# Will this change to a Trainium2 kernel pass its check?

The kernel runs 3 model parts in a row (gpt2xl, stablelm, starcoder3) on the 8 cores of one Trainium2 chip. It is written with Tile and Bass and kept as a source tree under src/, which a build step joins into one file. The check builds it, runs it in the instruction-level simulator with the race detector on, and compares the outputs with a reference. The source before the change passes.

## The change

~~~diff
--- a/src/common/consts.py
+++ b/src/common/consts.py
@@ -36,5 +36,7 @@
     nc.gpsimd.memset(stage, 1.0)
     nc.gpsimd.affine_select(stage, stage, [[-16, 8], [-1, 16]], ALU.is_equal, 0.0, base=0, channel_multiplier=1)
     nc.vector.memset(m.pick, 0.0)
-    nc.vector.tensor_reduce(m.pick[:, 32:48], stage.rearrange("p r a -> p a r"), mybir.AxisListType.X, ALU.max)
+    nc.vector.tensor_reduce(m.pick[:, 48:64], stage.rearrange("p r a -> p a r"), mybir.AxisListType.X, ALU.max)
+def rows_of(m, first, n):
+    return m.pick[:, 48 - first:48 - first + n]
 
--- a/src/common/norm.py
+++ b/src/common/norm.py
@@ -16,10 +16,10 @@
     s.last(m.dve, st, mv)
     return mark
 def scales(m, s, mv, eps, mark):
-    g, n = m.nc.gpsimd, mv.shape[0]
+    g, lo, n = m.nc.gpsimd, mv.start_partition(), mv.shape[0]
     m.pool.wait(mark)
     m.pool.wait(m.pool.tick(g.tensor_scalar(mv[:, 1:2], mv[:, 1:2], eps, None, ALU.add)))
-    m.pool.wait(m.pool.tick(g.tensor_tensor(mv[:, 2:3], mv[:, 1:2], m.minus_half[0:n, :], ALU.pow)))
+    m.pool.wait(m.pool.tick(g.tensor_tensor(mv[:, 2:3], mv[:, 1:2], m.minus_half[lo:lo + n, :], ALU.pow)))
     mark = m.pool.tick(g.tensor_scalar(mv[:, 3:4], mv[:, 0:1], mv[:, 2:3], -1.0, ALU.mult, ALU.mult))
     s.last(m.pool, mv, m.minus_half)
     return mark
--- a/src/common/tables.py
+++ b/src/common/tables.py
@@ -7,12 +7,12 @@
     m.ones = p("ones", "K", 768, [128, 128])
     m.cols1 = p("cols1", "K", 1024, [128, 64], F32)
     m.cols2 = p("cols2", "K", 1280, [128, 80], F32)
-    m.pick = p("pick", "K", 1600, [128, 80])
+    m.pick = p("pick", "K", 4032, [128, 112])
     m.minus_half = p("minus_half", "K", 1792, [128, 1], F32)
     m.warm = p("warm", "K", 2304, [128, 1], F32)
-    m.stage2 = p("stage2", "K", 4032, [80, 128])
+    m.stage2 = p("stage2", "H", 768, [80, 128])
     m.silu_free = [(), ()]
-    m.y0all = [m.nc.dram_tensor(f"y0all{h}", [8, 48, 1600], BF16)[:, :, :] for h in range(2)]
+    m.y0all = [m.nc.dram_tensor(f"y0all{n}", [8, rows, 1600], BF16)[:, :, :] for n, rows in enumerate((32, 64))]
     m.y1all = m.nc.dram_tensor("y1all", [8, 32, 2048], BF16)[:, :, :]
     m.y2all = m.nc.dram_tensor("y2all", [24, 3072], BF16)[:, :]
 
--- a/src/gpt2xl/config.py
+++ b/src/gpt2xl/config.py
@@ -6,7 +6,9 @@
 FF = 800
 FT = 7
 CHUNKS = [(n * 400, 400) for n in range(4)]
-HALVES = [(0, 48), (64, 112)]
+ROWS = 96
+def place(b):
+    return (b - 2) % 6
 def krows(k):
     return min(128, D - 128 * k)
 def frows(f):
--- a/src/gpt2xl/down.py
+++ b/src/gpt2xl/down.py
@@ -1,7 +1,7 @@
 from src.common import flip
 from src.gpt2xl import config as c
 def run(m, s, b, banks):
-    nc, at, hid = m.nc, 128 * (b % 3), m.hid[b // 3]
+    nc, at, hid = m.nc, 128 * (c.place(b) % 3), m.hid[c.place(b) // 3]
     for n, (a, size) in enumerate(c.CHUNKS):
         m.pe.wait(*banks[n].freed)
         for f in range(6):
--- a/src/gpt2xl/exchanges.py
+++ b/src/gpt2xl/exchanges.py
@@ -1,20 +1,22 @@
 from src.gpt2xl import config as c
 def scatter_mix(m, x, half):
-    lo, hi = c.HALVES[half]
-    x.scatter(m.mixown[lo:hi, :, :], m.mix[half][:, :, 0:192], "R (S a) i f -> S (i a) R f")
-    x.scatter(m.mix24[lo:hi, :, :], m.mix[half][:, :, 192:256], "R (S a) i f -> S (i a) R f")
+    for blocks in ((0, 2), (2, 3)) if not half else ((0, 3),):
+        lo = 16 * c.place(3 * half + blocks[0])
+        hi = lo + 16 * (blocks[1] - blocks[0])
+        src = m.mix[half][:, blocks[0]:blocks[1], :]
+        x.scatter(m.mixown[lo:hi, :, :], src[:, :, 0:192], "R (S a) i f -> S (i a) R f")
+        x.scatter(m.mix24[lo:hi, :, :], src[:, :, 192:256], "R (S a) i f -> S (i a) R f")
 def gather_h2(m, x):
     for h in range(2):
-        x.gather(m.h2T[h].rearrange("p r k t -> p r (k t)"), m.h2own[h].rearrange("p k t -> p (k t)"), "R p f -> S p R f")
+        x.gather(m.h2T[h].rearrange("p r k t -> p r (k t)"), m.h2own[:, h].rearrange("p k t -> p (k t)"), "R p f -> S p R f")
 def scatter_part(m, x, b):
     x.scatter(m.recv[b], m.part[b], "R (S a) n -> S (R a) n")
-def send_y0(m, x, half):
-    lo, hi = c.HALVES[half]
-    x.to_rank0(m.y0all[half], lambda rank: m.y0all[half][rank, :, :], m.y0[lo:hi, :])
-    m.nc.sync.dma_start(m.y0all[half][0, :, :], m.y0[lo:hi, :])
-def store_y0(m, half):
-    for i in range(3):
-        at = 384 * half + 128 * i
-        m.nc.sync.dma_start(m.outs[0][at:at + 128, :].rearrange("(r a) n -> r a n", r=8), m.y0all[half][:, 16 * i:16 * i + 16, :],
-                            cond=m.pid == 0)
+def send_y0(m, x, n):
+    lo, hi = ((64, 96), (0, 64))[n]
+    x.to_rank0(m.y0all[n], lambda rank: m.y0all[n][rank, :, :], m.y0[lo:hi, :])
+    m.nc.sync.dma_start(m.y0all[n][0, :, :], m.y0[lo:hi, :])
+def store_y0(m, n):
+    for i, b in enumerate(((0, 1), (2, 3, 4, 5))[n]):
+        m.nc.sync.dma_start(m.outs[0][128 * b:128 * b + 128, :].rearrange("(r a) n -> r a n", r=8),
+                            m.y0all[n][:, 16 * i:16 * i + 16, :], cond=m.pid == 0, max_dma_last_dim=1600)
 
--- a/src/gpt2xl/finish.py
+++ b/src/gpt2xl/finish.py
@@ -1,18 +1,19 @@
 from concourse import mybir
 from src.common import gemm
+from src.common.consts import rows_of
 from src.gpt2xl import config as c
 ALU = mybir.AluOpType
-def run(m, s, half, banks, chunks, after=None):
-    lo, hi = c.HALVES[half]
-    for n, (a, size) in enumerate(chunks):
-        bank = banks[n % len(banks)]
-        ps = bank.f32[lo:hi, 0:size]
-        pairs = [(m.pick[:, 32 - 16 * i:80 - 16 * i], m.recv[3 * half + i][:, a:a + size]) for i in range(3)]
+def run(m, s, blocks, banks, chunks, after=None):
+    lo, n = 16 * c.place(blocks[0]), 16 * len(blocks)
+    for i, (a, size) in enumerate(chunks):
+        bank = banks[i % len(banks)]
+        ps = bank.f32[lo:lo + n, 0:size]
+        pairs = [(rows_of(m, 16 * j, n), m.recv[b][:, a:a + size]) for j, b in enumerate(blocks)]
         m.dve.wait(gemm.chain(m, s, ps, bank, pairs))
-        mark = m.dve.tick(m.nc.vector.tensor_tensor(m.y0[lo:hi, a:a + size], ps, m.xres[lo:hi, a:a + size], ALU.add))
+        mark = m.dve.tick(m.nc.vector.tensor_tensor(m.y0[lo:lo + n, a:a + size], ps, m.xres[lo:lo + n, a:a + size], ALU.add))
         bank.freed = (mark,)
         s.last(m.dve, bank.f32, m.xres, m.y0)
         if after:
-            mark = after(n, a, size, mark)
+            mark = after(i, a, size, mark)
     return mark
 
--- a/src/gpt2xl/loads.py
+++ b/src/gpt2xl/loads.py
@@ -16,9 +16,9 @@
 def owned(m, s):
     parts = []
     for b in range(c.BLOCKS):
-        lo = 16 * (b % 3) + 64 * (b // 3)
+        lo = 16 * c.place(b)
         parts.append((m.xown[lo:lo + 16, :], m.ins["gpt2xl_x"][bass.ds(m.pid * 16 + 128 * b, 16), :]))
-    return m.stream.load(s, m.xown, parts), m.stream.load(s, m.rowb, [(m.rowb, m.ins["gpt2xl_b_o"][None, :].partition_broadcast(112))])
+    return m.stream.load(s, m.xown, parts), m.stream.load(s, m.rowb, [(m.rowb, m.ins["gpt2xl_b_o"][None, :].partition_broadcast(96))])
 def bias_down(m, s):
-    return m.stream.load(s, m.rowd, [(m.rowd, m.ins["gpt2xl_b_down"][None, :].partition_broadcast(112))])
+    return m.stream.load(s, m.rowd, [(m.rowd, m.ins["gpt2xl_b_down"][None, :].partition_broadcast(96))])
 
--- a/src/gpt2xl/norm2.py
+++ b/src/gpt2xl/norm2.py
@@ -5,20 +5,18 @@
 ALU = mybir.AluOpType
 CUT = 900
 def run(m, s, stats_mark, banks):
-    st, mv = m.st[0][0:112, :, :], m.mv[0][0:112, :]
+    st, mv = m.st[0][0:c.ROWS, :, :], m.mv[0][0:c.ROWS, :]
     mark = norm.aggregate(m, s, st, mv, 4, stats_mark)
     mark = norm.scales(m, s, mv, c.EPS, mark)
     ready = [norm.centred(m, s, line, m.xhat2[:, a:b], m.xres[:, a:b], mv, mark)
              for line, a, b in ((m.dve, 0, CUT), (m.act, CUT, c.D))]
     m.pool.wait(mark)
-    pad = [m.pool.tick(m.nc.gpsimd.memset(t[64:128, 12, :], 0.0)) for t in m.h2own]
-    s.last(m.pool, *m.h2own)
-    tiles = [(128 * k, c.krows(k)) for k in range(c.KT)]
+    pad = m.pool.tick(m.nc.gpsimd.memset(m.h2own[64:128, :, 12, :], 0.0))
+    s.last(m.pool, m.h2own)
     gains, biases = columns(m, 30, 43)
-    for h, (lo, hi) in enumerate(c.HALVES):
-        ps = flip.transposes(m, s, m.xhat2[lo:hi, :], tiles, banks[2 * h:2 * h + 2], 9, *ready)
-        dst = lambda k, t=m.h2own[h]: t[0:c.krows(k), k, :]
-        flip.scaled(m, s, ps, dst, gains, biases, *pad)
+    ps = flip.transposes(m, s, m.xhat2, [(128 * k, c.krows(k)) for k in range(c.KT)], banks, 9, *ready)
+    ps = [(t.rearrange("p (h t) -> p h t", h=2), mark, bank) for t, mark, bank in ps]
+    flip.scaled(m, s, ps, lambda k: m.h2own[0:c.krows(k), :, k, :], gains, biases, pad)
     return ready
 def with_bias(m, s, loaded, ready):
     m.pool.settle()
--- a/src/gpt2xl/plan.py
+++ b/src/gpt2xl/plan.py
@@ -10,26 +10,26 @@
     m.xhat = [p(f"centred{i}", "F", 3072 + 3200 * i, [128, c.D]) for i in range(3)]
     m.PT = [p(f"PT{i}", "F", 7680 + 4608 * i, [128, 6, c.HALF]) for i in range(2)]
     m.mix = [p(f"mix{h}", "F", 16896 + 1536 * h, [128, 3, 256]) for h in range(2)]
-    m.mixown = p("mixown", "F", 0, [112, 8, 192])
-    m.mix24 = p("mix24", "F", 3072, [112, 8, 64])
-    m.mixT = p("mixT", "F", 4096, [128, c.KT, 112])
-    m.xhat2 = p("xhat2", "F", 7680, [112, c.D])
-    m.h2own = [p(f"h2own{h}", "F", 10880 + 1248 * h, [128, c.KT, 48]) for h in range(2)]
+    m.mixown = p("mixown", "F", 0, [96, 8, 192])
+    m.mix24 = p("mix24", "F", 3072, [96, 8, 64])
+    m.mixT = p("mixT", "F", 4096, [128, c.KT, 96])
+    m.xhat2 = p("xhat2", "F", 7680, [96, c.D])
+    m.h2own = p("h2own", "F", 10880, [128, 2, c.KT, 48])
     m.part = [p(f"part{b}", "F", 3200 * b, [128, c.D]) for b in range(c.BLOCKS)]
     m.QT = [p(f"QT{h}", "G", 3072 * h, [128, c.SLOTS, c.HALF]) for h in range(2)]
     m.KTr = [p(f"KTr{h}", "G", 6144 + 3072 * h, [128, c.SLOTS, c.HALF]) for h in range(2)]
     m.V = p("V", "G", 12288, [128, c.BLOCKS, c.SLOTS, 65])
     m.hid = [p(f"hid{h}", "G", 5376 * h, [128, c.FT, c.HALF]) for h in range(2)]
-    m.y0 = p("y0own", "G", 10752, [112, c.D])
-    m.xres = p("xres", "H", 0, [112, c.D], F32)
+    m.y0 = p("y0own", "G", 10752, [96, c.D])
+    m.xres = p("xres", "H", 0, [96, c.D], F32)
     m.wo = p("wo", "A", 0, [128, c.KT, c.D])
     m.wup = p("wup", "B", 0, [128, c.KT, c.FF])
     m.wdn = p("wdn", "B", 20800, [128, 6, c.D])
     m.wdn6 = p("wdn6", "B", 40000, [128, 400])
     m.wup6 = p("wup6", "F", 13408, [128, c.KT, 128])
-    m.xown = p("xown", "D", 0, [112, c.D])
-    m.rowb = p("rowb", "D", 3200, [112, c.D])
-    m.rowd = p("rowd", "G", 10752, [112, c.D])
+    m.xown = p("xown", "D", 0, [96, c.D])
+    m.rowb = p("rowb", "D", 3200, [96, c.D])
+    m.rowd = p("rowd", "G", 10752, [96, c.D])
     m.stage1 = p("stage1", "H", 0, [26, 128])
     m.stage1b = p("stage1b", "H", 256, [4, 128])
     m.stage1c = p("stage1c", "H", 512, [33, 128])
--- a/src/gpt2xl/project.py
+++ b/src/gpt2xl/project.py
@@ -3,17 +3,12 @@
 from src.gpt2xl import config as c
 ALU = mybir.AluOpType
 def residual(m, s, free, loaded):
-    g = m.nc.gpsimd
     m.pool.settle()
-    m.pool.wait(free)
-    m.pool.wait(m.pool.tick(g.memset(m.xres[32:64, :], 0.0)), *loaded)
-    for lo, hi in c.HALVES:
-        m.pool.settle()
-        mark = m.pool.tick(g.tensor_tensor(m.xres[lo:hi, :], m.xown[lo:hi, :], m.rowb[lo:hi, :], ALU.add))
+    m.pool.wait(free, *loaded)
+    m.pool.tick(m.nc.gpsimd.tensor_tensor(m.xres, m.xown, m.rowb, ALU.add))
     s.last(m.pool, m.xres, m.xown, m.rowb)
-    return mark
 def turned(m, s, banks):
-    nc, n = m.nc, 112
+    nc, n = m.nc, c.ROWS
     pad = m.pool.tick(nc.gpsimd.memset(m.mixT[64:128, 12, :], 0.0))
     s.last(m.pool, m.mixT)
     flat = m.mixown.rearrange("p r f -> p (r f)")
@@ -29,14 +24,14 @@
     nc = m.nc
     for n, (a, size) in enumerate(c.CHUNKS):
         bank = banks[n]
-        ps = bank.f32[0:112, 0:size]
+        ps = bank.f32[0:c.ROWS, 0:size]
         pairs = [(m.mixT[:, k, :], m.wo[:, k, a:a + size]) for k in range(c.KT)]
         m.dve.wait(gemm.chain(m, s, ps, bank, pairs, *ready))
         mark = m.dve.tick(nc.vector.tensor_tensor(m.xres[:, a:a + size], ps, m.xres[:, a:a + size], ALU.add))
         bank.freed = (mark,)
         s.last(m.dve, bank.f32)
         m.dve.wait(mark)
-        mark = m.dve.tick(nc.vector.bn_stats(m.st[0][0:112, n, :], m.xres[:, a:a + size]))
+        mark = m.dve.tick(nc.vector.bn_stats(m.st[0][0:c.ROWS, n, :], m.xres[:, a:a + size]))
     s.last(m.dve, m.xres, m.st[0])
     return mark
 
--- a/src/schedule.py
+++ b/src/schedule.py
@@ -33,10 +33,6 @@
         rows = loads.owned(m, s)
         keys3.load(m, s, m.Kn, "k_past")
         weights(m, s, [(m.wg, "stablelm_w_gate"), (m.wu, "stablelm_w_up")])
-        for t in (m.mixown, m.mix24):
-            m.pool.tick(m.nc.gpsimd.memset(t[32:64, :, :], 0.0))
-        s.last(m.pool, m.mixown, m.mix24)
-        m.pool.settle()
         constants3.signed_sine(m, s)
         pads.later(m, s)
         staged = consts.turned(m, s, m.stage1c, m.cols1, 30, 33, m.bank[6])
@@ -70,51 +66,62 @@
     exchanges.scatter_part(m, x, b)
 def gpt2xl_down(m, x):
     low, high = m.bank[0:4], m.bank[4:8]
-    for b in range(4):
+    for b in range(3):
         block(m, x, b, (high, low)[b % 2])
     centred = {}
     def sums(s):
-        mark = finish.run(m, s, 0, high, c2.STATS, enter2.statistics(m, s))
+        mark = finish.run(m, s, (0, 1), low, c2.STATS, enter2.statistics(m, s))
         centred[0] = enter2.centre(m, s, mark)
-    block(m, x, 4, low, sums)
+    block(m, x, 3, low, sums)
     with section(m, "turn2") as s:
         enter2.turn(m, s, centred[0], m.bank[4])
     enter2.gather(m, x)
     enter3.gather_residual(m, x)
     exchanges.send_y0(m, x, 0)
-    block(m, x, 5, m.bank[5:8] + m.bank[0:1])
+    block(m, x, 4, high)
+    exchanges.store_y0(m, 0)
+    block(m, x, 5, low)
 def stablelm_up(m, x):
     with section(m, "hidden_a") as s:
-        for f in range(4):
-            hidden2.run(m, s, f, m.bank[1 + 2 * (f % 2):3 + 2 * (f % 2)])
+        for f in range(3):
+            hidden2.run(m, s, f, m.bank[4 + 2 * (f % 2):6 + 2 * (f % 2)])
             if not f:
-                after = m.pe.mark()
-                weights(m, s, [(m.w3[:, :, 0:384], "starcoder3_w_q"), (m.w3[:, :, 384:416], "starcoder3_w_k"), (m.w3[:, :, 416:448], "starcoder3_w_v")], after)
+                names = ((m.w3[:, :, 0:384], "w_q"), (m.w3[:, :, 384:416], "w_k"), (m.w3[:, :, 416:448], "w_v"))
+                weights(m, s, [(t, "starcoder3_" + name) for t, name in names], m.pe.mark())
                 m.stream.load(s, m.b3, [(m.b3[:, a:a + n], m.ins["starcoder3_" + name][None, :]) for a, name, n in ((0, "b_q", 384), (384, "b_k", 32), (416, "b_v", 32))])
                 m.stream.load(s, m.bo3, [(m.bo3, m.ins["starcoder3_b_o"][None, :])])
     with section(m, "finish_b") as s:
-        finish.run(m, s, 1, m.bank[5:8], c1.CHUNKS)
+        finish.run(m, s, (2, 3, 4, 5), m.bank[0:4], c1.CHUNKS)
     exchanges.send_y0(m, x, 1)
-    exchanges.store_y0(m, 0)
     with section(m, "hidden_b") as s:
-        for f in range(4, c2.FT):
-            hidden2.run(m, s, f, m.bank[1 + 2 * (f % 2):3 + 2 * (f % 2)])
+        for f in range(3, c2.FT):
+            hidden2.run(m, s, f, m.bank[4 + 2 * (f % 2):6 + 2 * (f % 2)])
         down2.pad(m, s)
 def stablelm_down(m, x):
-    with section(m, "down2_0") as s:
-        weights(m, s, [(m.wo3, "starcoder3_w_o")])
-        down2.run(m, s, 0, m.bank[4:8])
-    enter3.gather_parts(m, x)
-    with section(m, "down2_1") as s:
-        down2.run(m, s, 1, m.bank[0:4])
-    down2.scatter(m, x)
+    for n in range(4):
+        with section(m, f"down2_{n}") as s:
+            if not n:
+                weights(m, s, [(m.wo3, "starcoder3_w_o")])
+            down2.chunk(m, s, 0, n, m.bank[n])
+        enter3.gather_parts(m, x, n)
+    down2.scatter(m, x, 0)
+    with section(m, "rows3") as s:
+        for n in range(2):
+            down2.chunk(m, s, 1, n, m.bank[4 + n])
+        mark = enter3.rows(m, s, m.bank[0:4])
+        m.sp.wait(mark)
+        ready = enter3.centre(m, s, mark)
+        for n in range(2, 4):
+            down2.chunk(m, s, 1, n, m.bank[4 + n])
+    exchanges.store_y0(m, 1)
+    return ready
 def starcoder3(m, x):
-    with section(m, "enter3") as s:
-        mark = enter3.rows(m, s, m.bank[4:8])
-        ready = enter3.centre(m, s, mark)
+    ready = stablelm_down(m, x)
+    with section(m, "project3") as s:
         h3 = enter3.turn(m, s, ready, m.bank[0])
         project3.run(m, s, h3, m.bank[1])
     project3.scatter(m, x)
+    down2.scatter(m, x, 1)
     with section(m, "finish2") as s:
         down2.finish(m, s, m.bank[2:6])
     down2.send(m, x)
@@ -122,13 +129,12 @@
         ready = rotary3.run(m, s, m.bank[0])
         past, new = m.bank[1:3], m.bank[3]
         views, marks = scores3.raw(m, s, ready, past, new)
+        m.sp.wait(marks[1])
         mark = scores3.minus_max(m, s, views, marks, new, past, m.bank[0])
         marks = scores3.exponentials(m, s, views, mark, new, past)
-        m.sp.wait(marks[0])
         values3.run(m, s, marks, m.bank[4], m.bank[5])
+    down2.store(m)
     values3.gather(m, x)
-    exchanges.store_y0(m, 1)
-    down2.store(m)
     with section(m, "output3") as s:
         output3.run(m, s, m.bank[6])
     output3.send(m, x)
@@ -141,7 +147,7 @@
 def run(m):
     prologue(m)
     gpt2xl_attention(m)
-    phase(m, 6, [m.mixown, m.mix24, *m.h2T], gpt2xl_middle)
+    phase(m, 8, [m.mixown, m.mix24, *m.h2T], gpt2xl_middle)
     phase(m, 11, [*m.recv, m.h1T, m.y0odd, *m.y0all], gpt2xl_down, stablelm_up)
-    phase(m, 10, [m.p16, m.p8, *m.recv2, m.q72, m.kn, m.vn, m.mixall, m.y1all, m.y2all], stablelm_down, starcoder3)
+    phase(m, 19, [*m.p16, *m.p8, *m.recv2, m.q72, m.kn, m.vn, m.mixall, m.y1all, m.y2all], starcoder3)
 
--- a/src/stablelm/down.py
+++ b/src/stablelm/down.py
@@ -1,36 +1,40 @@
 from concourse import mybir
 from src.common import flip, gemm
+from src.common.consts import rows_of
 from src.stablelm import config as c
 ALU = mybir.AluOpType
-def run(m, s, j, banks, *ready):
-    n = 64 if j else 128
-    for i, (bank, (a, size)) in enumerate(zip(banks, c.CHUNKS)):
-        ps = bank.f32[0:n, 0:size]
-        pairs = [(m.hid2[0:c.frows(f), f, 128 * j:128 * j + n], m.wd2[0:c.frows(f), f, a:a + size]) for f in range(c.FT)]
-        mark = gemm.chain(m, s, ps, bank, pairs, *ready)
-        flip.copied(m, s, (m.dve, m.act)[i % 2], m.part2[j][0:n, a:a + size], ps, mark, bank)
+OWN = slice(64, 96)
+def chunk(m, s, j, n, bank):
+    a, rows = 512 * n, 64 if j else 128
+    ps = bank.f32[0:rows, :]
+    pairs = [(m.hid2[0:c.frows(f), f, 128 * j:128 * j + rows], m.wd2[0:c.frows(f), f, a:a + 512]) for f in range(c.FT)]
+    out = m.part2[4][0:rows, a:a + 512] if j else m.part2[n]
+    flip.copied(m, s, (m.dve, m.act)[n % 2], out, ps, gemm.chain(m, s, ps, bank, pairs), bank)
 def pad(m, s):
-    m.pool.tick(m.nc.gpsimd.memset(m.part2[1][64:128, :], 0.0))
-    s.last(m.pool, m.part2[1])
-def scatter(m, x):
-    for j in range(2):
-        x.scatter(m.recv2[j], m.part2[j], "R (S a) n -> S (R a) n")
+    m.pool.settle()
+    m.pool.tick(m.nc.gpsimd.memset(m.part2[4][64:128, :], 0.0))
+    s.last(m.pool, m.part2[4])
+def scatter(m, x, j):
+    for n in range(4) if not j else (4,):
+        out = m.recv2[0][:, 512 * n:512 * n + 512] if not j else m.recv2[1]
+        x.scatter(out, m.part2[n], "R (S a) n -> S (R a) n")
 def finish(m, s, banks):
+    y = m.y0[OWN, :]
     for bank, (a, size) in zip(banks, c.CHUNKS):
-        ps = bank.f32[0:32, 0:size]
-        pairs = [(m.pick[:, 32 - 16 * j:64 - 16 * j], m.recv2[j][:, a:a + size]) for j in range(2)]
+        ps = bank.f32[OWN, 0:size]
+        pairs = [(rows_of(m, 16 * j, 32), m.recv2[j][:, a:a + size]) for j in range(2)]
         m.dve.wait(gemm.chain(m, s, ps, bank, pairs))
         cut = min(size, c.DIN - a)
-        mark = m.dve.tick(m.nc.vector.tensor_tensor(m.y1[:, a:a + cut], ps[:, 0:cut], m.y0[0:32, a:a + cut], ALU.add))
+        mark = m.dve.tick(m.nc.vector.tensor_tensor(m.y1[OWN, a:a + cut], ps[:, 0:cut], y[:, a:a + cut], ALU.add))
         if cut < size:
-            mark = m.dve.tick(m.nc.vector.tensor_tensor(m.y1[:, a + cut:a + size], ps[:, cut:size], m.y0[0:32, 0:size - cut], ALU.add))
+            mark = m.dve.tick(m.nc.vector.tensor_tensor(m.y1[OWN, a + cut:a + size], ps[:, cut:size], y[:, 0:size - cut], ALU.add))
         bank.freed = (mark,)
         s.last(m.dve, bank.f32, m.y1, m.y0)
 def send(m, x):
-    x.to_rank0(m.y1all, lambda rank: m.y1all[rank, :, :], m.y1)
-    m.nc.sync.dma_start(m.y1all[0, :, :], m.y1)
+    x.to_rank0(m.y1all, lambda rank: m.y1all[rank, :, :], m.y1[OWN, :])
+    m.nc.sync.dma_start(m.y1all[0, :, :], m.y1[OWN, :])
 def store(m):
     for j, owners in ((0, 8), (1, 4)):
         m.nc.sync.dma_start(m.outs[1][128 * j:128 * j + 16 * owners, :].rearrange("(r a) n -> r a n", a=16),
-                            m.y1all[0:owners, 16 * j:16 * j + 16, :], cond=m.pid == 0)
+                            m.y1all[0:owners, 16 * j:16 * j + 16, :], cond=m.pid == 0, max_dma_last_dim=2048)
 
--- a/src/stablelm/enter.py
+++ b/src/stablelm/enter.py
@@ -2,24 +2,25 @@
 from src.common import norm
 from src.stablelm import config as c
 ALU = mybir.AluOpType
+OWN = slice(64, 96)
 def statistics(m, s):
     def after(n, a, size, mark):
         m.dve.wait(mark)
-        mark = m.dve.tick(m.nc.vector.bn_stats(m.st2[:, n, :], m.y0[0:32, a:a + size]))
+        mark = m.dve.tick(m.nc.vector.bn_stats(m.st2[OWN, n, :], m.y0[OWN, a:a + size]))
         s.last(m.dve, m.st2, m.y0)
         return mark
     return after
 def centre(m, s, mark):
-    mark = norm.aggregate(m, s, m.st2, m.mv2, 4, mark, again=1)
-    mark = norm.scales(m, s, m.mv2, c.EPS, mark)
-    return (norm.centred(m, s, m.dve, m.xhatl[:, 0:1600], m.y0[0:32, :], m.mv2, mark),
-            norm.centred(m, s, m.act, m.xhatl[:, 1600:2048], m.y0[0:32, 0:448], m.mv2, mark))
+    st, mv, out, y = m.st2[OWN, :, :], m.mv2[OWN, :], m.xhatl[OWN, :], m.y0[OWN, :]
+    mark = norm.scales(m, s, mv, c.EPS, norm.aggregate(m, s, st, mv, 4, mark, again=1))
+    return (norm.centred(m, s, m.dve, out[:, 0:1600], y, mv, mark),
+            norm.centred(m, s, m.act, out[:, 1600:2048], y[:, 0:448], mv, mark))
 def turn(m, s, ready, bank):
     nc = m.nc
     ps = bank.bf16[:, 0:512]
     m.pe.wait(*ready, *bank.freed)
     for k in range(c.KT):
-        inst = nc.tensor.transpose(ps[:, 32 * k:32 * k + 32], m.xhatl[:, 128 * k:128 * k + 128], m.ident[0:32, 0:32])
+        inst = nc.tensor.transpose(ps[:, 32 * k:32 * k + 32], m.xhatl[OWN, 128 * k:128 * k + 128], m.ident[OWN, OWN])
     mark = m.pe.tick(inst)
     s.last(m.pe, m.xhatl, m.ident, bank.f32)
     gain, bias = (m.cols2[:, a:a + 16].unsqueeze(2).to_broadcast([128, 16, 16]) for a in (0, 16))
--- a/src/stablelm/plan.py
+++ b/src/stablelm/plan.py
@@ -5,15 +5,15 @@
     m.wg = p("wg", "C", 0, [128, c.KT, c.FF])
     m.wu = p("wu", "C", 22528, [128, c.KT, c.FF])
     m.wd2 = p("wd2", "A", 0, [128, c.FT, c.D])
-    m.xhatl = p("xhatl", "F", 4096, [32, c.D])
-    m.h1own = [p(f"h1own{j}", "F", 8192 + 512 * j, [128, c.KT, 16]) for j in range(2)]
+    m.xhatl = p("xhatl", "F", 2048, [96, c.D])
+    m.h1own = [p(f"h1own{j}", "G", 13952 + 512 * j, [128, c.KT, 16]) for j in range(2)]
     m.h1T = p("h1T", "B", 0, [128, 16, 256])
     m.gained = p("gained", "F", 0, [128, 2, 256], F32)
-    m.part2 = [p(f"part2{j}", "B", 8448 + 4096 * j, [128, c.D]) for j in range(2)]
+    m.part2 = [p(f"part2{n}", "B", 8448 + 1024 * n, [128, 512]) for n in range(4)] + [p("part24", "B", 12544, [128, c.D])]
     m.hid2 = p("hid2", "G", 0, [128, c.FT, c.T])
     m.silu = [p(f"silu{i}", "G", 2304 + 768 * i, [128, c.T], F32) for i in range(2)]
     m.recv2 = [p(f"recv2{j}", "F", 9600 + 4096 * j, [128, c.D]) for j in range(2)]
-    m.y1 = p("y1own", "G", 4096, [32, c.D])
-    m.st2 = p("st2", "K", 1824, [32, 5, 6], F32)
-    m.mv2 = p("mv2", "K", 2272, [32, 4], F32)
+    m.y1 = p("y1own", "G", 4096, [96, c.D])
+    m.st2 = p("st2", "K", 1824, [96, 5, 6], F32)
+    m.mv2 = p("mv2", "K", 2272, [96, 4], F32)
 
--- a/src/starcoder3/enter.py
+++ b/src/starcoder3/enter.py
@@ -1,36 +1,37 @@
 from concourse import bass, mybir
-from src.common import gemm, norm
+from src.common import norm
+from src.common.consts import rows_of
 from src.starcoder3 import config as c
 ALU = mybir.AluOpType
-def gather_parts(m, x):
-    x.gather(m.p16, m.part2[0][1:33:2, :], "R p n -> S (R p) n")
-    x.gather(m.p8, m.part2[0][33:49:2, :], "R p n -> S (R p) n")
+def gather_parts(m, x, n):
+    x.gather(m.p16[n], m.part2[n][1:33:2, :], "R p n -> S (R p) n")
+    x.gather(m.p8[n], m.part2[n][33:49:2, :], "R p n -> S (R p) n")
 def gather_residual(m, x):
-    x.gather(m.y0odd, m.y0[1:16:2, :], "R p n -> S (R p) n")
+    x.gather(m.y0odd, m.y0[65:80:2, :], "R p n -> S (R p) n")
 def rows(m, s, banks):
-    nc = m.nc
+    nc, one, odd = m.nc, m.ident[0:24, 0:24], m.y0odd[0:24, :]
     for n, bank in enumerate(banks):
         a = 512 * n
-        ps = bank.f32[0:24, :]
-        pairs = [(m.pick[:, 32:56], m.p16[:, a:a + 512]), (m.pick8, m.p8[:, a:a + 512])]
-        m.dve.wait(gemm.chain(m, s, ps, bank, pairs))
-        cut = min(512, 1600 - a)
-        mark = m.dve.tick(nc.vector.tensor_tensor(m.x3[:, a:a + cut], ps[:, 0:cut], m.y0odd[0:24, a:a + cut], ALU.add))
+        ps, cut = bank.f32[0:24, :], min(512, 1600 - a)
+        m.pe.wait(*bank.freed)
+        nc.tensor.matmul(ps, rows_of(m, 0, 24), m.p16[n], start=True, stop=False)
+        nc.tensor.matmul(ps, m.pick8, m.p8[n], start=False, stop=False)
         if cut < 512:
-            mark = m.dve.tick(nc.vector.tensor_tensor(m.x3[:, a + cut:a + 512], ps[:, cut:512], m.y0odd[0:24, 0:512 - cut], ALU.add))
+            nc.tensor.matmul(ps[:, cut:512], one, odd[:, 0:512 - cut], start=False, stop=False)
+        m.act.wait(m.pe.tick(nc.tensor.matmul(ps[:, 0:cut], one, odd[:, a:a + cut], start=False, stop=True)))
+        s.last(m.pe, bank.f32, m.pick, m.pick8, m.p16[n], m.p8[n], m.y0odd, m.ident)
+        mark = m.act.tick(nc.scalar.copy(m.x3[:, a:a + 512], ps))
         bank.freed = (mark,)
-        s.last(m.dve, bank.f32, m.y0odd)
+        s.last(m.act, bank.f32, m.x3)
         m.dve.wait(mark)
         mark = m.dve.tick(nc.vector.bn_stats(m.st3[:, n, :], m.x3[:, a:a + 512]))
     s.last(m.dve, m.x3, m.st3)
     return mark
 def centre(m, s, mark):
-    m.pool.wait(mark)
+    mark = norm.scales(m, s, m.mv3, c.EPS, norm.aggregate(m, s, m.st3, m.mv3, 4, mark, again=2))
+    ready = [norm.centred(m, s, line, m.xhat3[:, a:b], m.x3[:, a:b], m.mv3, mark) for line, a, b in ((m.dve, 0, 1280), (m.act, 1280, 2048))]
     whole = m.pool.tick(m.nc.gpsimd.tensor_copy(m.x3[:, 2048:3072], m.x3[:, 0:1024]))
     s.last(m.pool, m.x3)
-    mark = norm.aggregate(m, s, m.st3, m.mv3, 4, mark, again=2)
-    mark = norm.scales(m, s, m.mv3, c.EPS, mark)
-    ready = [norm.centred(m, s, line, m.xhat3[:, a:b], m.x3[:, a:b], m.mv3, mark) for line, a, b in ((m.dve, 0, 1280), (m.act, 1280, 2048))]
     m.stream.load(s, m.x3own, [(m.x3own, m.x3[:, bass.ds(m.pid * 384, 384)])], whole, reads=(m.x3,))
     return ready
 def turn(m, s, ready, bank):
--- a/src/starcoder3/plan.py
+++ b/src/starcoder3/plan.py
@@ -8,8 +8,8 @@
     m.y0odd = p("y0odd", "B", 16896, [64, 1600])
     m.w3 = p("w3", "B", 20800, [128, c.KT, 448])
     m.wo3 = p("wo3", "C", 0, [128, c.KT, 384])
-    m.p16 = p("p16", "D", 0, [128, 2048])
-    m.p8 = p("p8", "D", 4096, [64, 2048])
+    m.p16 = [p(f"p16{n}", "D", 1024 * n, [128, 512]) for n in range(4)]
+    m.p8 = [p(f"p8{n}", "D", 4096 + 1024 * n, [64, 512]) for n in range(4)]
     m.x3 = p("x3", "D", 8192, [24, c.D])
     m.xhat3 = p("xhat3", "D", 14336, [24, 2048])
     m.y3 = p("y3", "D", 0, [24, 384])
~~~

## Review

The change moves pick to K 4032 with 112 columns, stage2 to H 768, and reshapes tiles in D, F, G and K. Which tiles are placed in the regions K, H, D and G over src, and at which offsets?

~~~text
$ grep -rnE '"[KHDG]", [0-9]|def p\(|p = ' src
src/starcoder3/plan.py:4:    p = m.arena.place
src/starcoder3/plan.py:11:    m.p16 = p("p16", "D", 0, [128, 2048])
src/starcoder3/plan.py:12:    m.p8 = p("p8", "D", 4096, [64, 2048])
src/starcoder3/plan.py:13:    m.x3 = p("x3", "D", 8192, [24, c.D])
src/starcoder3/plan.py:14:    m.xhat3 = p("xhat3", "D", 14336, [24, 2048])
src/starcoder3/plan.py:15:    m.y3 = p("y3", "D", 0, [24, 384])
src/starcoder3/plan.py:16:    m.x3own = p("x3own", "D", 1024, [24, 384])
src/starcoder3/plan.py:17:    m.mixc = p("mixc", "D", 18432, [128, 24, 24])
src/starcoder3/plan.py:18:    m.h3T = p("h3T", "G", 8192, [128, c.KT, 24])
src/starcoder3/plan.py:35:    m.P3 = p("P3", "G", 0, [128, c.NJ, c.NS])
src/starcoder3/plan.py:36:    m.pnew = p("pnew", "G", 1600, [3, 72])
src/starcoder3/plan.py:37:    m.mixT3 = p("mixT3", "G", 1792, [128, 72])
src/starcoder3/plan.py:38:    m.rs = p("rs", "G", 1984, [128, 72], F32)
src/starcoder3/plan.py:39:    m.mixall = p("mixall", "G", 2304, [128, 8, 72])
src/starcoder3/plan.py:41:    m.gained3 = p("gained3", "D", 4096, [128, c.KT, 24], F32)
src/starcoder3/plan.py:42:    m.mv3 = p("mv3", "K", 2272, [24, 4], F32)
src/starcoder3/plan.py:43:    m.cosb = p("cosb", "K", 3040, [72, 64])
src/starcoder3/plan.py:44:    m.sinb = p("sinb", "K", 3168, [72, 64])
src/starcoder3/plan.py:45:    m.ss = p("ss", "K", 3296, [72, 2, 64], F32)
src/starcoder3/plan.py:46:    m.st3 = p("st3", "K", 1952, [24, 6, 6], F32)
src/starcoder3/plan.py:47:    m.pick8 = p("pick8", "K", 3808, [64, 24])
src/starcoder3/plan.py:48:    m.mask3 = p("mask3", "K", 3872, [3, 2, 3, 12])
src/starcoder3/rotary.py:22:    tp = bank.bf16
src/common/lines.py:4:        self.name, self.e, self.sem, self.step = name, engine, m.tc.alloc_semaphore("line_" + name), step
src/common/lines.py:46:    m.pe, m.act, m.dve, m.pool, m.sp = (
src/common/tables.py:3:    p = m.arena.place
src/common/tables.py:4:    m.ident = p("ident", "K", 0, [128, 128])
src/common/tables.py:5:    m.mask_qk = p("mask_qk", "K", 256, [128, 128])
src/common/tables.py:6:    m.mask_kq = p("mask_kq", "K", 512, [128, 128])
src/common/tables.py:7:    m.ones = p("ones", "K", 768, [128, 128])
src/common/tables.py:8:    m.cols1 = p("cols1", "K", 1024, [128, 64], F32)
src/common/tables.py:9:    m.cols2 = p("cols2", "K", 1280, [128, 80], F32)
src/common/tables.py:10:    m.pick = p("pick", "K", 1600, [128, 80])
src/common/tables.py:11:    m.minus_half = p("minus_half", "K", 1792, [128, 1], F32)
src/common/tables.py:12:    m.warm = p("warm", "K", 2304, [128, 1], F32)
src/common/tables.py:13:    m.stage2 = p("stage2", "K", 4032, [80, 128])
src/gpt2xl/plan.py:4:    p = m.arena.place
src/gpt2xl/plan.py:19:    m.QT = [p(f"QT{h}", "G", 3072 * h, [128, c.SLOTS, c.HALF]) for h in range(2)]
src/gpt2xl/plan.py:20:    m.KTr = [p(f"KTr{h}", "G", 6144 + 3072 * h, [128, c.SLOTS, c.HALF]) for h in range(2)]
src/gpt2xl/plan.py:21:    m.V = p("V", "G", 12288, [128, c.BLOCKS, c.SLOTS, 65])
(61 lines in all)
~~~

In K, stage2 lay at 4032 before, the pick placed there now needs 224 bytes, and mv2 and mv3 share 2272. Tables.py:3 names m.arena.place: where do stage2, pick and waits such as stream.load and settle appear?

~~~text
$ grep -rnE 'stage2|def place|def last|def settle|def tick|def wait|def phase|def section|def load|def overlay|silu_free|m\.pick\b|def after|def done|m\.arena|arena\.' src
src/main.py:22:    m.bank = m.arena.bank
src/starcoder3/plan.py:3:def place(m):
src/starcoder3/plan.py:4:    p = m.arena.place
src/starcoder3/enter.py:15:        pairs = [(m.pick[:, 32:56], m.p16[:, a:a + 512]), (m.pick8, m.p8[:, a:a + 512])]
src/starcoder3/keys.py:3:def load(m, s, dst, name, *after):
src/schedule.py:43:        consts.turned(m, s, m.stage2, m.cols2, 0, 80, m.bank[7])
src/schedule.py:135:def phase(m, sems, outs, *stages):
src/common/arena.py:28:    def place(self, name, zone, at, shape, dtype=BF16):
src/common/lines.py:6:    def tick(self, inst):
src/common/lines.py:10:    def wait(self, *marks):
src/common/lines.py:18:    def settle(self):
src/common/lines.py:23:    def last(self, line, *tensors):
src/common/lines.py:26:            self.ends.setdefault(name, [self.m.arena.whole[name], {}])[1][line.name] = (line, line.n)
src/common/lines.py:35:def section(m, name):
src/common/stream.py:8:    def load(self, s, dst, parts, *after, reads=(), by=None):
src/common/tables.py:2:def place(m):
src/common/tables.py:3:    p = m.arena.place
src/common/tables.py:10:    m.pick = p("pick", "K", 1600, [128, 80])
src/common/tables.py:13:    m.stage2 = p("stage2", "K", 4032, [80, 128])
src/common/tables.py:14:    m.silu_free = [(), ()]
src/common/consts.py:38:    nc.vector.memset(m.pick, 0.0)
src/common/consts.py:39:    nc.vector.tensor_reduce(m.pick[:, 32:48], stage.rearrange("p r a -> p a r"), mybir.AxisListType.X, ALU.max)
src/build.py:158:def load(name):
src/build.py:181:    def place(name):
src/gpt2xl/plan.py:3:def place(m):
src/gpt2xl/plan.py:4:    p = m.arena.place
src/gpt2xl/vectors.py:27:        parts += row_parts(m.stage2, i[name], at, n)
src/gpt2xl/vectors.py:28:    m.stream.load(s, m.stage2, parts)
src/gpt2xl/finish.py:10:        pairs = [(m.pick[:, 32 - 16 * i:80 - 16 * i], m.recv[3 * half + i][:, a:a + size]) for i in range(3)]
src/stablelm/down.py:21:        pairs = [(m.pick[:, 32 - 16 * j:64 - 16 * j], m.recv2[j][:, a:a + size]) for j in range(2)]
src/stablelm/plan.py:3:def place(m):
src/stablelm/plan.py:4:    p = m.arena.place
src/stablelm/enter.py:6:    def after(n, a, size, mark):
src/stablelm/hidden.py:12:    m.act.wait(out[0][1], *m.silu_free[f % 2])
src/stablelm/hidden.py:16:    banks[0].freed, banks[1].freed, m.silu_free[f % 2] = (a,), (d,), (d,)
~~~

Stage2 is filled at vectors.py:27-28 and turned at schedule.py:43; pick is written at consts.py:38-39; placement is in common/arena.py:28. Do the zones allow the new offsets, such as stage2 at H 768, and what keeps tiles in a shared zone apart?

~~~text
$ cat -n src/common/arena.py | sed -n '1,60p'
1	from concourse import mybir
2	BF16, F32 = mybir.dt.bfloat16, mybir.dt.float32
3	P = 128
4	SLAB = 212_800
5	ZONE = dict(
6	    A=0,
7	    B=41_600,
8	    C=84_800,
9	    D=129_856,
10	    E=149_824,
11	    F=166_720,
12	    G=186_688,
13	    H=202_112,
14	    K=208_512,
15	)
16	class Bank:
17	    def __init__(self, nc, n):
18	        self.f32 = nc.alloc_psum_tensor(f"bank{n}", [P, 512], F32)[:]
19	        self.bf16 = self.f32.bitcast(BF16)
20	        self.freed = ()
21	class Arena:
22	    def __init__(self, nc):
23	        self.nc = nc
24	        self.base = (nc.sbuf_base + 31) // 32 * 32
25	        self.slab = nc.alloc_sbuf_tensor("slab", [P, SLAB], mybir.dt.uint8)
26	        self.bank = [Bank(nc, n) for n in range(8)]
27	        self.whole = {b.f32.tensor.name: b.f32 for b in self.bank}
28	    def place(self, name, zone, at, shape, dtype=BF16):
29	        size = 4 if dtype == F32 else 2
30	        for n in shape[1:]:
31	            size *= n
32	        start = ZONE[zone] + at
33	        assert start % 32 == 0 and start + size <= SLAB, (name, start, size)
34	        t = self.nc.alloc_sbuf_tensor_at(name, list(shape), dtype, offset=self.base + start)[:]
35	        self.whole[t.tensor.name] = t
36	        return t
~~~

Zone K spans 208512 to 212800, so pick (4032 plus 224, that is 4256) fits in 4288, and place checks only size and alignment; it keeps no tiles apart. The diff rewrites src/schedule.py: in which order do the sections run there?

~~~text
$ cat -n src/schedule.py | sed -n '18,97p'
18	def weights(m, s, names, *after):
19	    for dst, name in names:
20	        m.stream.load(s, dst, tiled(dst, m.ins[name]), *after)
21	def prologue(m):
22	    front.start(m)
23	    vectors.first(m)
24	    consts.make(m)
25	    scratch = m.mixT.rearrange("p k t -> p (k t)")
26	    consts.pick(m, scratch[:, 0:128].rearrange("p (r a) -> p r a", r=8))
27	    constants3.pick8(m, scratch[0:64, 128:192].rearrange("p (r a) -> p r a", r=8))
28	    constants3.make(m)
29	    pads.first(m)
30	def gpt2xl_attention(m):
31	    front.run(m)
32	    with section(m, "own") as s:
33	        rows = loads.owned(m, s)
34	        keys3.load(m, s, m.Kn, "k_past")
35	        weights(m, s, [(m.wg, "stablelm_w_gate"), (m.wu, "stablelm_w_up")])
36	        for t in (m.mixown, m.mix24):
37	            m.pool.tick(m.nc.gpsimd.memset(t[32:64, :, :], 0.0))
38	        s.last(m.pool, m.mixown, m.mix24)
39	        m.pool.settle()
40	        constants3.signed_sine(m, s)
41	        pads.later(m, s)
42	        staged = consts.turned(m, s, m.stage1c, m.cols1, 30, 33, m.bank[6])
43	        consts.turned(m, s, m.stage2, m.cols2, 0, 80, m.bank[7])
44	        project.residual(m, s, staged, rows)
45	def gpt2xl_middle(m, x):
46	    state = ({}, {}, {})
47	    attention.run_a(m, state)
48	    exchanges.scatter_mix(m, x, 0)
49	    attention.run_b(m, state)
50	    exchanges.scatter_mix(m, x, 1)
51	    with section(m, "project") as s:
52	        rowd = loads.bias_down(m, s)
53	        mixT = project.turned(m, s, m.bank[0:2])
54	        pads.repeated(m, s)
55	        mark = project.multiply(m, s, mixT, m.bank[2:6])
56	        ready = norm2.run(m, s, mark, m.bank[6:8] + m.bank[0:2])
57	        norm2.with_bias(m, s, (rowd,), ready)
58	    exchanges.gather_h2(m, x)
59	    with section(m, "keys") as s:
60	        keys3.turn(m, s, m.bank[2:6])
61	    with section(m, "up0") as s:
62	        up.run(m, s, 0, m.bank[0:4], lambda mark: (weights(m, s, [(m.wd2, "stablelm_w_down")], mark), keys3.load(m, s, m.V3, "v_past")))
63	    with section(m, "up1") as s:
64	        up.run(m, s, 1, m.bank[0:4])
65	def block(m, x, b, banks, before=None):
66	    with section(m, f"down{b}") as s:
67	        if before:
68	            before(s)
69	        down.run(m, s, b, banks)
70	    exchanges.scatter_part(m, x, b)
71	def gpt2xl_down(m, x):
72	    low, high = m.bank[0:4], m.bank[4:8]
73	    for b in range(4):
74	        block(m, x, b, (high, low)[b % 2])
75	    centred = {}
76	    def sums(s):
77	        mark = finish.run(m, s, 0, high, c2.STATS, enter2.statistics(m, s))
78	        centred[0] = enter2.centre(m, s, mark)
79	    block(m, x, 4, low, sums)
80	    with section(m, "turn2") as s:
81	        enter2.turn(m, s, centred[0], m.bank[4])
82	    enter2.gather(m, x)
83	    enter3.gather_residual(m, x)
84	    exchanges.send_y0(m, x, 0)
85	    block(m, x, 5, m.bank[5:8] + m.bank[0:1])
86	def stablelm_up(m, x):
87	    with section(m, "hidden_a") as s:
88	        for f in range(4):
89	            hidden2.run(m, s, f, m.bank[1 + 2 * (f % 2):3 + 2 * (f % 2)])
90	            if not f:
91	                after = m.pe.mark()
92	                weights(m, s, [(m.w3[:, :, 0:384], "starcoder3_w_q"), (m.w3[:, :, 384:416], "starcoder3_w_k"), (m.w3[:, :, 416:448], "starcoder3_w_v")], after)
93	                m.stream.load(s, m.b3, [(m.b3[:, a:a + n], m.ins["starcoder3_" + name][None, :]) for a, name, n in ((0, "b_q", 384), (384, "b_k", 32), (416, "b_v", 32))])
94	                m.stream.load(s, m.bo3, [(m.bo3, m.ins["starcoder3_b_o"][None, :])])
95	    with section(m, "finish_b") as s:
96	        finish.run(m, s, 1, m.bank[5:8], c1.CHUNKS)
97	    exchanges.send_y0(m, x, 1)
~~~

The arena listing gave the zones; the waits inside a section are looked for in the lines helper. The earlier grep printed src/common/lines.py:6-35 with tick, wait, settle, last and section. What orders tiles that share bytes inside a section, and what do the last calls the diff alters do?

~~~text
$ cat -n src/common/lines.py | sed -n '1,75p'
1	from contextlib import contextmanager
2	class Line:
3	    def __init__(self, m, name, engine, step=1):
4	        self.name, self.e, self.sem, self.step = name, engine, m.tc.alloc_semaphore("line_" + name), step
5	        self.n, self.seen, self.part = 0, {}, None
6	    def tick(self, inst):
7	        inst.then_inc(self.sem, self.step)
8	        self.n += self.step
9	        return self, self.n, self.part
10	    def wait(self, *marks):
11	        for mark in marks:
12	            if mark is None or mark[2] != self.part or self.seen.get(mark[0].name, 0) >= mark[1]:
13	                continue
14	            self.seen[mark[0].name] = mark[1]
15	            self.e.wait_ge(mark[0].sem, mark[1])
16	    def mark(self):
17	        return self, self.n, self.part
18	    def settle(self):
19	        self.wait(self.mark())
20	class Section:
21	    def __init__(self, m, serial):
22	        self.m, self.ends, self.serial = m, {}, serial
23	    def last(self, line, *tensors):
24	        for t in tensors:
25	            name = t.tensor.name
26	            self.ends.setdefault(name, [self.m.arena.whole[name], {}])[1][line.name] = (line, line.n)
27	    def fill(self, done):
28	        for t, by in self.ends.values():
29	            for line, n in by.values():
30	                done.setdefault((line.sem, n), []).append(t)
31	        for line in self.m.lines:
32	            if line.n:
33	                done.setdefault((line.sem, line.n), [])
34	@contextmanager
35	def section(m, name):
36	    done, s = {}, Section(m, m.sections)
37	    m.sections += 1
38	    for line in m.lines:
39	        line.n, line.seen, line.part = 0, {}, s.serial
40	    with m.tc.tile_critical(name=name, done=done):
41	        yield s
42	        s.fill(done)
43	def make(m):
44	    nc = m.nc
45	    m.sections = 0
46	    m.pe, m.act, m.dve, m.pool, m.sp = (
47	        Line(m, n, e) for n, e in (("pe", nc.tensor), ("act", nc.scalar), ("dve", nc.vector), ("pool", nc.gpsimd), ("sp", nc.sync)))
48	    m.lines = [m.pe, m.act, m.dve, m.pool, m.sp]
~~~

Lines.py shows waits only by explicit marks, and done releases tensors at line counts; it does not show how Tile orders sections. In schedule.py:42-44 residual waits on stage1c's mark, not stage2's, while stage2 now lies at H 768 under xres (H 0, 6400 bytes). What does consts.turned return and wait for?

~~~text
$ cat -n src/common/consts.py | sed -n '1,42p'
1	from concourse import mybir
2	from src.common.arena import BF16, F32
3	ALU = mybir.AluOpType
4	NEVER = -1e30
5	def make(m):
6	    g = m.nc.gpsimd
7	    g.memset(m.ident, 1.0)
8	    g.affine_select(m.ident, m.ident, [[-1, 128]], ALU.is_equal, 0.0, base=0, channel_multiplier=1)
9	    g.memset(m.mask_qk, 0.0)
10	    g.affine_select(m.mask_qk, m.mask_qk, [[-1, 128]], ALU.is_ge, NEVER, base=0, channel_multiplier=1)
11	    g.memset(m.mask_kq, 0.0)
12	    g.affine_select(m.mask_kq, m.mask_kq, [[1, 128]], ALU.is_ge, NEVER, base=0, channel_multiplier=-1)
13	    g.memset(m.ones, 1.0)
14	    g.memset(m.minus_half, -0.5)
15	    m.nc.scalar.activation(m.warm, m.minus_half, mybir.ActivationFunctionType.Exp)
16	def rows(queue, stage, vector, at, n):
17	    full = n // 128
18	    queue.dma_start(stage[at:at + full, :], vector[0:full * 128].rearrange("(r c) -> r c", c=128))
19	    if n % 128:
20	        queue.dma_start(stage[at + full:at + full + 1, 0:n % 128], vector[full * 128:n][None, :])
21	def columns(m, stage, cols, n, bank):
22	    nc = m.nc
23	    nc.tensor.transpose(m.bank[bank].bf16[:, 0:n], stage[0:n, :], m.ident[0:n, 0:n])
24	    nc.vector.tensor_copy(cols[:, 0:n], m.bank[bank].bf16[:, 0:n])
25	def turned(m, s, stage, cols, at, n, bank, *ready):
26	    ps = bank.bf16[:, 0:n]
27	    m.pe.wait(*ready, *bank.freed)
28	    m.dve.wait(m.pe.tick(m.nc.tensor.transpose(ps, stage[0:n, :], m.ident[0:n, 0:n])))
29	    mark = m.dve.tick(m.nc.vector.tensor_copy(cols[:, at:at + n], ps))
30	    bank.freed = (mark,)
31	    s.last(m.pe, stage, m.ident, bank.f32)
32	    s.last(m.dve, cols, bank.f32)
33	    return mark
34	def pick(m, stage):
35	    nc = m.nc
36	    nc.gpsimd.memset(stage, 1.0)
37	    nc.gpsimd.affine_select(stage, stage, [[-16, 8], [-1, 16]], ALU.is_equal, 0.0, base=0, channel_multiplier=1)
38	    nc.vector.memset(m.pick, 0.0)
39	    nc.vector.tensor_reduce(m.pick[:, 32:48], stage.rearrange("p r a -> p a r"), mybir.AxisListType.X, ALU.max)
~~~

Turned returns the dve mark of its own copy, so staged covers stage1c's transpose, not stage2's; stage2's transpose at schedule.py:43 comes later on PE and gives a later mark that is dropped. Residual also waits on loaded from loads.owned. What do the docs say orders accesses inside a tile_critical?

~~~text
$ grep -rnE 'tile_critical|race detector|happens.before|vector clock|\brac(e|es|y)\b' docs
(library or docs, not printed)
~~~

The marks of loaded come from m.stream.load, which the second grep printed at src/common/stream.py:8. Which queue, semaphore and count do those load marks carry, and can any of them follow stage2's transpose?

~~~text
$ cat -n src/common/stream.py | sed -n '1,40p'
1	from src.common.lines import Line
2	RING = 8
3	class Stream:
4	    def __init__(self, m):
5	        self.m, self.n = m, 0
6	        self.slots = [Line(m, f"load{i}", None, step=16) for i in range(RING)]
7	        m.lines += self.slots
8	    def load(self, s, dst, parts, *after, reads=(), by=None):
9	        slot, line = self.slots[self.n % RING], by or self.m.sp
10	        self.n += 1
11	        if slot.n:
12	            line.wait(slot.mark())
13	        line.wait(*after)
14	        for to, src in parts:
15	            mark = slot.tick(line.e.dma_start(to, src))
16	        s.last(slot, dst, *reads)
17	        return mark
18	def tiled(dst, src):
19	    n, rest = divmod(src.shape[0], 128)
20	    parts = [(dst[:, 0:n, :], src[0:n * 128, :].rearrange("(k p) n -> p k n", p=128))]
21	    return parts + ([(dst[0:rest, n, :], src[n * 128:, :])] if rest else [])
~~~

Stream marks ride on load slots, counted 16 per dma_start, so the loads of xown and rowb carry no PE or DVE count; docs/trainium-docs/programming-models/02-tile.md:118 says Tile adds no waits between a critical section's instructions. Which other tiles share zone H, and where are xres, stage1c and the stage2 loader vectors used?

~~~text
$ grep -rnE '"H"|xres|stage1c|stage2|vectors\.|def (first|second|later|repeated|signed_sine|residual|owned)|staged|residual\(' src
src/starcoder3/constants.py:5:def signed_sine(m, s):
src/starcoder3/enter.py:8:def gather_residual(m, x):
src/schedule.py:23:    vectors.first(m)
src/schedule.py:42:        staged = consts.turned(m, s, m.stage1c, m.cols1, 30, 33, m.bank[6])
src/schedule.py:43:        consts.turned(m, s, m.stage2, m.cols2, 0, 80, m.bank[7])
src/schedule.py:44:        project.residual(m, s, staged, rows)
src/schedule.py:83:    enter3.gather_residual(m, x)
src/common/tables.py:13:    m.stage2 = p("stage2", "K", 4032, [80, 128])
src/gpt2xl/norm2.py:11:    ready = [norm.centred(m, s, line, m.xhat2[:, a:b], m.xres[:, a:b], mv, mark)
src/gpt2xl/norm2.py:26:    mark = m.pool.tick(m.nc.gpsimd.tensor_tensor(m.xres, m.xres, m.rowd, ALU.add))
src/gpt2xl/norm2.py:27:    s.last(m.pool, m.xres, m.rowd)
src/gpt2xl/project.py:5:def residual(m, s, free, loaded):
src/gpt2xl/project.py:9:    m.pool.wait(m.pool.tick(g.memset(m.xres[32:64, :], 0.0)), *loaded)
src/gpt2xl/project.py:12:        mark = m.pool.tick(g.tensor_tensor(m.xres[lo:hi, :], m.xown[lo:hi, :], m.rowb[lo:hi, :], ALU.add))
src/gpt2xl/project.py:13:    s.last(m.pool, m.xres, m.xown, m.rowb)
src/gpt2xl/project.py:35:        mark = m.dve.tick(nc.vector.tensor_tensor(m.xres[:, a:a + size], ps, m.xres[:, a:a + size], ALU.add))
src/gpt2xl/project.py:39:        mark = m.dve.tick(nc.vector.bn_stats(m.st[0][0:112, n, :], m.xres[:, a:a + size]))
src/gpt2xl/project.py:40:    s.last(m.dve, m.xres, m.st[0])
src/gpt2xl/front.py:16:        bv = vectors.of_values(m, s)
src/gpt2xl/front.py:20:        stage = vectors.of_heads(m, s)
src/gpt2xl/front.py:23:        vectors.rest(m, s)
src/gpt2xl/plan.py:24:    m.xres = p("xres", "H", 0, [112, c.D], F32)
src/gpt2xl/plan.py:33:    m.stage1 = p("stage1", "H", 0, [26, 128])
src/gpt2xl/plan.py:34:    m.stage1b = p("stage1b", "H", 256, [4, 128])
src/gpt2xl/plan.py:35:    m.stage1c = p("stage1c", "H", 512, [33, 128])
src/gpt2xl/vectors.py:4:def first(m):
src/gpt2xl/vectors.py:6:    m.nc.vector.memset(m.stage1c, 0.0)
src/gpt2xl/vectors.py:22:        parts += row_parts(m.stage1c, i["gpt2xl_" + name], at, n)
src/gpt2xl/vectors.py:23:    parts[-1:] = [(m.stage1c[32:33, a:a + 32], i["gpt2xl_b_up"][768:800][None, :]) for a in range(0, 128, 32)]
src/gpt2xl/vectors.py:24:    m.stream.load(s, m.stage1c, parts)
src/gpt2xl/vectors.py:27:        parts += row_parts(m.stage2, i[name], at, n)
src/gpt2xl/vectors.py:28:    m.stream.load(s, m.stage2, parts)
src/gpt2xl/finish.py:12:        mark = m.dve.tick(m.nc.vector.tensor_tensor(m.y0[lo:hi, a:a + size], ps, m.xres[lo:hi, a:a + size], ALU.add))
src/gpt2xl/finish.py:14:        s.last(m.dve, bank.f32, m.xres, m.y0)
src/gpt2xl/pads.py:2:def first(m):
src/gpt2xl/pads.py:16:def later(m, s):
src/gpt2xl/pads.py:21:def repeated(m, s):
src/gpt2xl/loads.py:16:def owned(m, s):
~~~

Does anything in residual before the change, such as settle or the HALVES loop, order the xres write after a second dve count?

~~~text
$ cat -n src/gpt2xl/project.py | sed -n '1,30p'
1	from concourse import mybir
2	from src.common import flip, gemm
3	from src.gpt2xl import config as c
4	ALU = mybir.AluOpType
5	def residual(m, s, free, loaded):
6	    g = m.nc.gpsimd
7	    m.pool.settle()
8	    m.pool.wait(free)
9	    m.pool.wait(m.pool.tick(g.memset(m.xres[32:64, :], 0.0)), *loaded)
10	    for lo, hi in c.HALVES:
11	        m.pool.settle()
12	        mark = m.pool.tick(g.tensor_tensor(m.xres[lo:hi, :], m.xown[lo:hi, :], m.rowb[lo:hi, :], ALU.add))
13	    s.last(m.pool, m.xres, m.xown, m.rowb)
14	    return mark
15	def turned(m, s, banks):
16	    nc, n = m.nc, 112
17	    pad = m.pool.tick(nc.gpsimd.memset(m.mixT[64:128, 12, :], 0.0))
18	    s.last(m.pool, m.mixT)
19	    flat = m.mixown.rearrange("p r f -> p (r f)")
20	    ps = flip.transposes(m, s, flat, [(128 * k, 128) for k in range(12)], banks, 8)
21	    last = banks[1].bf16[0:64, 4 * n:5 * n]
22	    mark = m.pe.tick(nc.tensor.transpose(last, m.mix24[:, 0, :], m.ident[0:n, 0:n]))
23	    s.last(m.pe, m.mix24, banks[1].f32)
24	    a = flip.copied(m, s, m.dve, m.mixT[:, 0:8, :], banks[0].bf16[:, 0:8 * n].rearrange("p (k t) -> p k t", t=n), ps[0][1], banks[0])
25	    b = flip.copied(m, s, m.act, m.mixT[:, 8:12, :], banks[1].bf16[:, 0:4 * n].rearrange("p (k t) -> p k t", t=n), mark, banks[1])
26	    b = flip.copied(m, s, m.act, m.mixT[0:64, 12, :], last, mark, banks[1])
27	    return a, b, pad
28	def multiply(m, s, ready, banks):
29	    nc = m.nc
30	    for n, (a, size) in enumerate(c.CHUNKS):
~~~

H holds stage1, stage1b, stage1c and xres, and the old residual took its order from outside Pool from free and from loaded, the marks of two loads. The hazards still open are the stage2 read against the xres write at H 768, the part bytes under xhatl, and the phase counts 8 and 19. Does the simulator's race detector in lib judge by semaphore order or by time?

~~~text
$ grep -rnE 'race.?detect|RaceDetect|class .*Race|DataRace' lib/concourse
(library or docs, not printed)
~~~

Lib/concourse/race_detector.pyi printed clocks (sender_clock), so order is likely judged by semaphore clocks. The stage2 read against the xres write stays unordered on the lines read. One way to another outcome remains from the diff: do start_partition and max_dma_last_dim, which norm.py and exchanges.py newly call, exist in lib?

~~~text
$ grep -rnE 'def start_partition|max_dma_last_dim: ' lib/concourse
(library or docs, not printed)
~~~

Both names are declared: start_partition at ap.pyi:82, and max_dma_last_dim in stubs, though whether the dma_start signature takes it was not checked. The pair stage2 and xres in zone H remains. Does the run report an access by Pool to xres that nothing orders with PE's read of stage2?

## Verdict

1. The change moves stage2 ([80, 128], 256 bytes) from K 4032 to H 768 and gives K 4032 to pick. xres lies at H 0 with 1600 x 4 = 6400 bytes, so it covers H 768 to 1024 on partitions 0 to 79. arena.py:28-36 checks only alignment and the slab's end.
2. Pick's 224 bytes end at K 4256, inside 4288 bytes (arena.py:4, 14). That closes its size; stage2 no longer lies there.
3. In section "own", schedule.py:42 keeps staged, the DVE mark of stage1c's copy. Line 43 turns stage2 afterwards and drops its mark. consts.py:27-29 gives that transpose a later PE tick and that copy a later DVE tick.
4. residual waits for its own Pool ticks, for staged and for the loads of xown and rowb. stream.py:13-17 puts those marks on load slots. None of these marks follows stage2's transpose.
5. Before, stage2 in K made this harmless: staged protected stage1c at H 512. Now Pool writes xres while PE may still read stage2. By the Tile page (02-tile.md:118), Tile itself puts no wait between two instructions of a critical section, so the order has to come from the kernel's own waits.
6. This risk weighs most and should fire as a data race in each core's run.
7. Still open: part tiles under xhatl, the wait counts inside phases of 8 and 19, PSUM bank order, and whether dma_start accepts max_dma_last_dim. They weigh less, since no conflict was read there.

Forecast: data race.

## The check

~~~text
tile_stack_gpt2xl_stablelm_starcoder3.py: 42 modules, 1414 lines
E   concourse.bass_interp.WorkerRaceCondition: Worker process crashed during simulation: 1 (exit code 1), 2 (exit code 1), 3 (exit code 1), 4 (exit code 1), 5 (exit code 1), 6 (exit code 1), 7 (exit code 1), 8 (exit code 1)
E   Worker 1 raised bass_rust.RaceCondition: Single-core race (core 0)
E   WRITE(timed_kernel/xres_149) without proper synchronization with prior op READ(timed_kernel/stage2_103) which is PE instruction #264, but this WRITE is only synchronized with PE instructions through #263.
E   Prior Instruction I-979 :  PE Matmult wait:S[line_dve]>=56 out=[dt.bfloat16@bank7_set:[[1024, 128], [1, 80]]] in=[dt.bfloat16@timed_kernel/ident_94_set:[[128, 80], [1, 80]], dt.bfloat16@timed_kernel/stage2_103_set:[[128, 80], [1, 128]]] start_tensor_calc=True stop_tensor_calc=True is_transpose=True tile_size=(128, 128) tile_position=(0, 0)  update:S[line_pe]++1 layer=timed_kernel
E   Current Instruction I-986 :  PL TensorTensor wait:S[DMAHW0_88]>=16 out=[dt.float32@timed_kernel/xres_149_set:[[1600, 96], [1, 1600]]] in=[dt.bfloat16@timed_kernel/xown_155_set:[[1600, 96], [1, 1600]], dt.bfloat16@timed_kernel/rowb_156_set:[[1600, 96], [1, 1600]]] op=AluOpType.add  update:S[line_pool]++1 layer=timed_kernel
E   Prior READ AP: PhysicalAccessPattern(ap=[[128, 80], [1, 128]], offset=0, dtype=dt.bfloat16, dynamic_ap_info=None, memref='timed_kernel/stage2_103', memsetref='timed_kernel/stage2_103_set', shape_register=None, bass_ap=None)
E   Current WRITE AP: PhysicalAccessPattern(ap=[[1600, 96], [1, 1600]], offset=0, dtype=dt.float32, dynamic_ap_info=None, memref='timed_kernel/xres_149', memsetref='timed_kernel/xres_149_set', shape_register=None, bass_ap=None)
E   Shadow view of prior READ:457
E   Shadow view of current WRITE:679
E   Prior Instruction Traceback:
E     File "test_sim_stack_gpt2xl_stablelm_starcoder3.py", line 1161, in test_tile_stack_gpt2xl_stablelm_starcoder3
E       _rtest()
E     File "test_sim_stack_gpt2xl_stablelm_starcoder3.py", line 867, in test_tile_stack_gpt2xl_stablelm_starcoder3
E       _ret = tile_stack_gpt2xl_stablelm_starcoder3_kernel(tc, ins, outs)
E     File "src/main.py:30, in tile_stack_gpt2xl_stablelm_starcoder3_kernel
E       schedule__run(m)
E     File "src/schedule.py:149, in schedule__run
E       schedule__gpt2xl_attention(m)
E     File "src/schedule.py:39, in schedule__gpt2xl_attention
E       common_consts__turned(m, s, m.stage2, m.cols2, 0, 80, m.bank[7])
E     File "src/common/consts.py:28, in common_consts__turned
E       m.dve.wait(m.pe.tick(m.nc.tensor.transpose(ps, stage[0:n, :], m.ident[0:n, 0:n])))
E   Current Instruction Traceback:
E     File "test_sim_stack_gpt2xl_stablelm_starcoder3.py", line 1161, in test_tile_stack_gpt2xl_stablelm_starcoder3
E       _rtest()
E     File "test_sim_stack_gpt2xl_stablelm_starcoder3.py", line 867, in test_tile_stack_gpt2xl_stablelm_starcoder3
E       _ret = tile_stack_gpt2xl_stablelm_starcoder3_kernel(tc, ins, outs)
E     File "src/main.py:30, in tile_stack_gpt2xl_stablelm_starcoder3_kernel
E       schedule__run(m)
E     File "src/schedule.py:149, in schedule__run
E       schedule__gpt2xl_attention(m)
E     File "src/schedule.py:40, in schedule__gpt2xl_attention
E       gpt2xl_project__residual(m, s, staged, rows)
E     File "src/gpt2xl/project.py:8, in gpt2xl_project__residual
E       m.pool.tick(m.nc.gpsimd.tensor_tensor(m.xres, m.xown, m.rowb, gpt2xl_project__ALU.add))
E   caused by RuntimeError: in instruction I-986: OpDebugInfo(OpDebugInfoData { op_name: None, tensorizer_id: None, filename: Some("tile_stack_gpt2xl_stablelm_starcoder3.py"), lineno: Some(684), bass_funcname: Some("gpt2xl_project__residual"), kernel_name: Some("test_tile_stack_gpt2xl_stablelm_starcoder3:timed_kernel"), 
E   (The other workers' errors are in this exception's `raised`, and on stderr.)
1 failed
~~~

## Finding the cause

The check reports xres written by Pool at project.py:8 while PE is covered only through #263 and #264 reads stage2. The fix depends on the present text of section "own". What do the changed lines of schedule.py around the two turned calls and residual read?

~~~text
$ cat -n src/schedule.py | sed -n '30,42p'
30	def gpt2xl_attention(m):
31	    front.run(m)
32	    with section(m, "own") as s:
33	        rows = loads.owned(m, s)
34	        keys3.load(m, s, m.Kn, "k_past")
35	        weights(m, s, [(m.wg, "stablelm_w_gate"), (m.wu, "stablelm_w_up")])
36	        constants3.signed_sine(m, s)
37	        pads.later(m, s)
38	        staged = consts.turned(m, s, m.stage1c, m.cols1, 30, 33, m.bank[6])
39	        consts.turned(m, s, m.stage2, m.cols2, 0, 80, m.bank[7])
40	        project.residual(m, s, staged, rows)
41	def gpt2xl_middle(m, x):
42	    state = ({}, {}, {})
~~~

Lines 38-40 of schedule.py confirm that staged holds the mark of stage1c's copy and that stage2's mark is dropped at line 39. The patch keeps the mark of the second turn for residual. Does the check then pass, or does it name another pair of accesses?

The message names Pool's write of xres (project.py:8) against PE's read of stage2 (consts.py:28), PE instruction 264, while the write is ordered only through 263. The change moved stage2 in tables.py from K 4032 to H 768, inside xres at H 0 with 6400 bytes. In section "own", schedule.py:38 keeps as staged the DVE mark of stage1c's copy. Line 39 then turns stage2 with a later PE tick and DVE tick and drops the mark, and residual waits on staged and on DMA loads. So Pool may write xres before the stage2 transpose has read its rows. The later DVE mark follows both transposes: DVE waits for each PE tick, and its copies are issued in order.

~~~diff
--- a/src/schedule.py
+++ b/src/schedule.py
@@ -35,8 +35,8 @@
         weights(m, s, [(m.wg, "stablelm_w_gate"), (m.wu, "stablelm_w_up")])
         constants3.signed_sine(m, s)
         pads.later(m, s)
-        staged = consts.turned(m, s, m.stage1c, m.cols1, 30, 33, m.bank[6])
-        consts.turned(m, s, m.stage2, m.cols2, 0, 80, m.bank[7])
+        consts.turned(m, s, m.stage1c, m.cols1, 30, 33, m.bank[6])
+        staged = consts.turned(m, s, m.stage2, m.cols2, 0, 80, m.bank[7])
         project.residual(m, s, staged, rows)
 def gpt2xl_middle(m, x):
     state = ({}, {}, {})
~~~

Pool waits for the DVE count after both copies, so the xres write follows both transposes, and the reported race should be gone. The kernel likely passes. A different fault in a later phase is possible, since the run stopped in section "own" and the later sections were not judged.

~~~text
tile_stack_gpt2xl_stablelm_starcoder3.py: 42 modules, 1414 lines
Relative error of output 0 in the simulator: 3.959e-03
Relative error of output 1 in the simulator: 5.572e-03
Relative error of output 2 in the simulator: 6.180e-03
1 passed
~~~

## Why

The change moved stage2 in src/common/tables.py from K 4032 to H 768, inside the 6400 bytes of xres at H 0. In section "own" of src/schedule.py, residual waited on staged, the DVE mark of stage1c's copy; stage2 was turned afterwards and its mark was dropped. Pool's write of xres was therefore ordered with PE only through instruction 263, while instruction 264 read stage2, and the check raised RaceCondition on that pair. Taking staged from the stage2 turn, with no other edit, made the check pass, so the runs isolate the missing order. In these runs, residual's write of xres held when the DVE mark it waited for came from the last turn in "own" of a tile lying under xres, and raced when such a tile was turned after that mark.

Read before the verdict: src/common/arena.py:1-60, src/schedule.py:18-97, src/common/lines.py:1-75, src/common/consts.py:1-42, src/common/stream.py:1-40, src/gpt2xl/project.py:1-30.
